# Will this change to a Trainium2 kernel pass its check?

The kernel runs 3 model parts in a row (f5, fnetb, gmlpl) on the 8 cores of one Trainium2 chip. It is written with Tile and Bass and kept as a source tree under src/, which a build step joins into one file. The check builds it, runs it in the instruction-level simulator with the race detector on, and compares the outputs with a reference. The source before the change passes.

## The change

~~~diff
--- a/src/f5/config.py
+++ b/src/f5/config.py
@@ -5,6 +5,6 @@
 EPS = 1e-6
 SCALE = 0.125
 PER_CORE = D // CORES
-WARM_FIRST, WARM_TURN, WARM_MIX, WARM_NORM, WARM_TOKENS = 16, 24, 8, 9, 10
-WARM_STEP = 5
+WARM_FIRST, WARM_TURN, WARM_MIX, WARM_NORM, WARM_TOKENS = 16, 24, 8, 8, 10
+WARM_STEP = 3
 
--- a/src/f5/front.py
+++ b/src/f5/front.py
@@ -27,9 +27,9 @@
     first.scale_by_act(2)
     first.scale(1)
     first.scale(3)
-    modulate.add_one(nc, s, early)
     first.finish(4)
     spread = rope.spread(nc, s, b)
+    added = modulate.add_one(nc, s, early)
     first.scale(5)
     first.scale(4)
     s.wait(nc.tensor, early.ready)
@@ -38,6 +38,7 @@
         first.turn(a)
         if n:
             warm(nc, arena, consts, 0, n, cols=128, at=SPARE)
+    s.wait(nc.vector, added)
     mod = modulate.total(nc, s, b, consts, arena.bank(1, modulate.NEAR, at=SPARE), b.near, 0, early.col("b_mod", 0, modulate.NEAR))
     last = first.turn(4, {1: mod})
     s.at(last, *arena.banks(0))
--- a/src/f5/modulate.py
+++ b/src/f5/modulate.py
@@ -25,7 +25,7 @@
     for m in (1, 4):
         col = early.col("b_mod", 8 * m, KD)
         last = nc.gpsimd.tensor_scalar_add(col, col, 1.0)
-    s.up("pool", last)
+    return s.up("pool", last)
 def total(nc, s, b, consts, out, every, first, bias):
     n = every.shape[1]
     for u in range(n):
--- a/src/f5/rope.py
+++ b/src/f5/rope.py
@@ -13,7 +13,7 @@
     marks = []
     for t, two in enumerate((b.cos2, b.sin2)):
         src = b.cs[:, t, :, :].unsqueeze(3).unsqueeze(2).broadcast_to([128, KT, 2, 32, 2])
-        marks.append(s.up("pool", nc.gpsimd.tensor_copy(two[:, :, :].rearrange("p a (h i u) -> p a h i u", h=2, u=2), src)))
+        marks.append(s.up("act", nc.scalar.copy(two[:, :, :].rearrange("p a (h i u) -> p a h i u", h=2, u=2), src)))
     return marks
 def turn(nc, arena, s, b, consts, marks):
     for t, two in enumerate((b.cos2, b.sin2)):
@@ -22,8 +22,8 @@
             out = spare(arena, 2 + 3 * t + a // 2)[:, (a % 2) * 128 : (a % 2) * 128 + 128]
             last = nc.tensor.transpose(out, two[:, 2 * (2 - a // 2) + a % 2, :], consts.eye)
     s.up("pe", last)
-    s.keep(b.cs[:, :, :, :], by="pool")
-    s.keep(b.cos2[:, :, :], b.sin2[:, :, :], by="pe pool")
+    s.keep(b.cs[:, :, :, :], by="act")
+    s.keep(b.cos2[:, :, :], b.sin2[:, :, :], by="pe act")
 def take(nc, arena, s, b, bank, free=None):
     t, j = (bank - 2) // 3, (bank - 2) % 3
     dst = (b.cosT, b.sinT)[t][:, :].rearrange("p (c b i) -> p b c i", b=BLOCKS, i=BLOCK)[:, j]
--- a/src/fnetb/config.py
+++ b/src/fnetb/config.py
@@ -4,5 +4,5 @@
 KH = KD // 2
 EPS = 1e-6
 HALF_D = D // 2
-WARM_MIX, WARM_NORM, WARM_END, WARM_STEP, WARM_SHARE, WARM_SPREAD = (12, 14), 3, 8, 4, 4, 5
+WARM_MIX, WARM_NORM, WARM_END, WARM_STEP, WARM_SHARE, WARM_SPREAD = (6, 14), 3, 8, 4, 4, 5
 
--- a/src/fnetb/stages.py
+++ b/src/fnetb/stages.py
@@ -36,7 +36,7 @@
         if i == 0:
             stream.together(vectors.load(f, ins, 1))
             stream.hold()
-            stream.load(weights[0][6:] + up[:2] + down[:1])
+            stream.load(weights[0][6:] + up[:2])
             stream.hold(2)
             stream.load(up[2:])
             fed(k, i)
@@ -58,9 +58,9 @@
                 vectors.spread(nc, arena, s, f, consts)
             keep_warm(nc, arena, sections, consts, 6, WARM_SPREAD)
             stream.hold()
-            stream.load(down[1:2])
+            stream.load(down[:1])
             stream.hold(2)
-            stream.load(down[2:])
+            stream.load(down[1:])
             value_weights(stream, g, ins, me)
             small_loads(stream, g, own, ins, me)
             stream.hold(3)
~~~

## Review

The change moves add_one after rope.spread in src/f5/front.py, moves two copies to the scalar engine in rope.py, and shifts loads in fnetb. What stands around add_one, spread and the waits in front.py?

~~~text
$ cat -n src/f5/front.py | sed -n '1,80p'
1	from src.common.warm import warm
2	from src.f5 import modulate, rope
3	from src.f5.config import WARM_FIRST, WARM_TURN
4	from src.f5.ln1 import FirstNorm
5	SPARE = 384
6	def near(nc, arena, s, b, consts):
7	    consts.fill(nc, s)
8	    out = arena.bank(0, modulate.NEAR, at=SPARE)
9	    s.wait(nc.tensor, modulate.silu_cond(nc, s, b, consts, arena.bank16(1, 1, at=2 * SPARE)))
10	    mark = modulate.product(nc, s, b, b.w_near, modulate.NEAR, out)
11	    modulate.rows(nc, s, consts, b.near_part, arena.bank(1, 128, rows=modulate.NEAR, at=SPARE), b.near_rows, modulate.copy(nc, s, out, b.near_part, mark))
12	    s.keep(b.w_near[:, :], b.silu16[:, :], b.cond[:, :], by="pe act")
13	    s.keep(b.half[:, :], b.silu[:, :], b.near_rows[:, :], by="act")
14	    s.keep(b.near_part[:, :], *arena.banks(0), by="pe act")
15	def run(nc, arena, s, b, consts, early):
16	    turned = early.transpose(nc, s, arena.bank16(0, early.n, at=2 * SPARE + 32), consts)
17	    first = FirstNorm(nc, arena, s, b, consts)
18	    first.stats(0)
19	    first.stats_by_act(1)
20	    early.copy(nc, s, turned)
21	    first.stats(2)
22	    first.scale_by_act(0)
23	    first.stats(3)
24	    first.finish(1)
25	    first.stats_by_act(4)
26	    first.stats(5)
27	    first.scale_by_act(2)
28	    first.scale(1)
29	    first.scale(3)
30	    modulate.add_one(nc, s, early)
31	    first.finish(4)
32	    spread = rope.spread(nc, s, b)
33	    first.scale(5)
34	    first.scale(4)
35	    s.wait(nc.tensor, early.ready)
36	    warm(nc, arena, consts, 0, WARM_FIRST, cols=128, at=SPARE)
37	    for a, n in ((0, WARM_TURN), (1, 2), (3, 2), (5, 2), (2, 0)):
38	        first.turn(a)
39	        if n:
40	            warm(nc, arena, consts, 0, n, cols=128, at=SPARE)
41	    mod = modulate.total(nc, s, b, consts, arena.bank(1, modulate.NEAR, at=SPARE), b.near, 0, early.col("b_mod", 0, modulate.NEAR))
42	    last = first.turn(4, {1: mod})
43	    s.at(last, *arena.banks(0))
44	    rope.turn(nc, arena, s, b, consts, spread)
45	    first.keep()
46	    s.at(mod, b.mod[:, :])
47	    s.keep(b.near[:, :, :], consts.raw[:, :], consts.all[:, :], *arena.banks(*range(2, 8)), by="pe")
48	    s.keep(early.rows[:, :], early.cols[:, :], by="pe act dve pool")
~~~

The change has rope.spread signal the act semaphore and rope.turn keep its tiles by act. What else in rope.py reads or writes cs, cos2 and sin2?

~~~text
$ cat -n src/f5/rope.py | sed -n '1,60p'
1	from concourse import mybir
2	from src.f5.config import BLOCK, BLOCKS, CORES, KT, T
3	ALU, ACTF = mybir.AluOpType, mybir.ActivationFunctionType
4	HALF = T // 2
5	BY_DVE = (2, 3)
6	def by_position(x):
7	    return x.rearrange("p (c b i) -> p c b i", b=BLOCKS, i=BLOCK)
8	def by_row(x):
9	    return x.rearrange("p (b c i) -> p c b i", b=BLOCKS, i=BLOCK)
10	def spare(arena, bank):
11	    return arena.bank16(bank, 256, at=768)
12	def spread(nc, s, b):
13	    marks = []
14	    for t, two in enumerate((b.cos2, b.sin2)):
15	        src = b.cs[:, t, :, :].unsqueeze(3).unsqueeze(2).broadcast_to([128, KT, 2, 32, 2])
16	        marks.append(s.up("pool", nc.gpsimd.tensor_copy(two[:, :, :].rearrange("p a (h i u) -> p a h i u", h=2, u=2), src)))
17	    return marks
18	def turn(nc, arena, s, b, consts, marks):
19	    for t, two in enumerate((b.cos2, b.sin2)):
20	        s.wait(nc.tensor, marks[t])
21	        for a in range(KT):
22	            out = spare(arena, 2 + 3 * t + a // 2)[:, (a % 2) * 128 : (a % 2) * 128 + 128]
23	            last = nc.tensor.transpose(out, two[:, 2 * (2 - a // 2) + a % 2, :], consts.eye)
24	    s.up("pe", last)
25	    s.keep(b.cs[:, :, :, :], by="pool")
26	    s.keep(b.cos2[:, :, :], b.sin2[:, :, :], by="pe pool")
27	def take(nc, arena, s, b, bank, free=None):
28	    t, j = (bank - 2) // 3, (bank - 2) % 3
29	    dst = (b.cosT, b.sinT)[t][:, :].rearrange("p (c b i) -> p b c i", b=BLOCKS, i=BLOCK)[:, j]
30	    src = spare(arena, bank).rearrange("p (c i) -> p c i", c=CORES)
31	    if bank in BY_DVE:
32	        return s.up("dve", nc.vector.tensor_copy(dst, src))
33	    s.wait(nc.scalar, free)
34	    return s.up("act", nc.scalar.copy(dst, src))
~~~

The change has modulate.add_one return its mark. What do add_one and total in modulate.py touch, and which waits do they set?

~~~text
$ cat -n src/f5/modulate.py | sed -n '1,70p'
1	from concourse import mybir
2	from src.f5.config import KD
3	ALU, ACTF = mybir.AluOpType, mybir.ActivationFunctionType
4	NEAR, FAR = 2 * KD, 4 * KD
5	ROWS = 16
6	def silu_cond(nc, s, b, consts, out):
7	    s.wait(nc.tensor, consts.filled)
8	    s.wait(nc.scalar, s.up("pe", nc.tensor.transpose(out, b.cond[:, :], consts.ones[0:1, 0:1])))
9	    s.up("act", nc.scalar.activation(b.silu[:, :], out, ACTF.Tanh, scale=0.5))
10	    s.wait(nc.scalar, s.up("act", nc.scalar.activation(b.half[:, :], out, ACTF.Identity, scale=0.5)))
11	    return s.up("act", nc.scalar.activation(b.silu16[:, :], b.silu[:, :], ACTF.Identity, bias=b.half[:, :], scale=b.half[:, :]))
12	def product(nc, s, b, w, n, out):
13	    for j in range(n):
14	        last = nc.tensor.matmul(out[:, j : j + 1], w[:, j * 128 : (j + 1) * 128], b.silu16[:, :], start=True, stop=True)
15	    return s.up("pe", last)
16	def copy(nc, s, out, part, mark):
17	    s.wait(nc.scalar, mark)
18	    return s.up("act", nc.scalar.copy(part[:, :], out))
19	def rows(nc, s, consts, part, turned, dst, copied):
20	    s.wait(nc.tensor, copied)
21	    s.wait(nc.scalar, s.up("pe", nc.tensor.transpose(turned, part[:, :], consts.eye32)))
22	    return s.up("act", nc.scalar.copy(dst[:, :], turned))
23	def add_one(nc, s, early):
24	    s.wait(nc.gpsimd, early.ready)
25	    for m in (1, 4):
26	        col = early.col("b_mod", 8 * m, KD)
27	        last = nc.gpsimd.tensor_scalar_add(col, col, 1.0)
28	    s.up("pool", last)
29	def total(nc, s, b, consts, out, every, first, bias):
30	    n = every.shape[1]
31	    for u in range(n):
32	        last = nc.tensor.matmul(out[:, ROWS * u : ROWS * (u + 1)], every[:, u, :], consts.stack32, start=True, stop=True)
33	    s.wait(nc.vector, s.up("pe", last))
34	    return s.up("dve", nc.vector.tensor_tensor(b.mod[:, first : first + ROWS * n], out, bias, ALU.add))
35	def turn(nc, s, b, consts, out, mark):
36	    s.wait(nc.tensor, mark)
37	    s.wait(nc.scalar, s.up("pe", nc.tensor.transpose(out, b.mod[:, :], consts.eye32)))
38	    s.keep(b.mod[:, :], consts.raw[:, :], by="pe dve")
39	    return s.up("act", nc.scalar.copy(b.modT[:, :], out), b.modT[:, :])
40	def gates(nc, arena, s, b, consts):
41	    for i, m in enumerate((2, 5)):
42	        for h in range(2):
43	            out = arena.bank(2 * i + h, 512, rows=b.gates.shape[0])
44	            for c in range(4):
45	                one = consts.eye32[0:48, 8 * m + 4 * h + c : 8 * m + 4 * h + c + 1].broadcast_to([48, b.gates.shape[0]])
46	                last = nc.tensor.matmul(out[:, c * 128 : (c + 1) * 128], one, b.modT[:, :], start=True, stop=True)
47	            engine, line, move = ((nc.scalar, "act", nc.scalar.copy), (nc.vector, "dve", nc.vector.tensor_copy))[h]
48	            s.wait(engine, s.up("pe", last))
49	            s.up(line, move(b.gates[:, i, h * 512 : (h + 1) * 512], out))
50	    s.keep(b.modT[:, :], consts.raw[:, :], by="pe")
51	    s.keep(b.gates[:, :, :], *arena.banks(*range(4)), by="pe act dve")
~~~

The change moves down[:1] from one load group to a later one in src/fnetb/stages.py. What order of loads and holds stands there?

~~~text
$ cat -n src/fnetb/stages.py | sed -n '1,80p'
1	from src.common.exchange import open_to, share_tokens, stored_by_first, to_first, to_sibling
2	from src.common.warm import Pulse, keep_warm
3	from src.fnetb import layer as fnet
4	from src.fnetb import norm2, vectors
5	from src.fnetb.config import WARM_END, WARM_MIX, WARM_SHARE, WARM_SPREAD, WARM_STEP
6	from src.gmlpl.loads import other_weights, small_loads, value_weights
7	from src.outputs import y0_moves, y0_stores
8	def crossed(recv, part):
9	    return [(recv[0:64, :], part[64:, :]), (recv[64:, :], part[0:64, :])]
10	def fed(k, i):
11	    with k.sections.open(f"fed{i}", "pe act dve pool") as s:
12	        fnet.fed(k.nc, k.arena, s, k.f, k.cols, k.consts, i, k.stream)
13	    keep_warm(k.nc, k.arena, k.sections, k.consts, 2, WARM_END)
14	def run(k, me):
15	    nc, tc, arena, sections, stream, consts, ins, outs = k.nc, k.tc, k.arena, k.sections, k.stream, k.consts, k.ins, k.outs
16	    b, f, g, cols, own, weights = k.b, k.f, k.g, k.cols, k.own, k.weights
17	    for h in range(2):
18	        nc.vector.tensor_copy(f.xp[0:64, 384 * h : 384 * h + 384], b.y[h][0:64, :])
19	    up, down = weights[1][:3], weights[1][3:]
20	    stream.hold()
21	    stream.load(weights[0][5:6])
22	    for i in range(2):
23	        y0 = (b.y0[:, :, :],) if i == 0 else ()
24	        with open_to(tc, *(r[:, :] for r in f.mixr), *y0, sems=4 if i == 0 else 3, tied=False, stream="pair") as cc:
25	            for n, y in enumerate((*b.y, b.y_rest) if i == 0 else ()):
26	                nc.gpsimd.tensor_copy(b.y_all[:, 384 * n : 384 * n + y.shape[1]], y[:, :])
27	            with sections.open(f"mixed{i}", "pe act dve") as s:
28	                fnet.mixed(nc, arena, s, f, consts, i, stream)
29	            if i == 0:
30	                with sections.open("vectors0", "pe act") as s:
31	                    vectors.spread(nc, arena, s, f, consts)
32	            keep_warm(nc, arena, sections, consts, 4, WARM_MIX[i])
33	            to_sibling(tc, cc, [crossed(f.mixr[h], f.mixp[h]) for h in range(2)])
34	            if i == 0:
35	                to_first(tc, cc, y0_moves(b), 3, counted=False)
36	        if i == 0:
37	            stream.together(vectors.load(f, ins, 1))
38	            stream.hold()
39	            stream.load(weights[0][6:] + up[:2] + down[:1])
40	            stream.hold(2)
41	            stream.load(up[2:])
42	            fed(k, i)
43	        with open_to(tc, *(r[:, :] for r in f.recv), sems=3, tied=False, stream="pair") as cc:
44	            if i == 1:
45	                fed(k, i)
46	            to_sibling(tc, cc, [crossed(f.recv[h], f.part[h]) for h in range(2)])
47	        if i == 0:
48	            with open_to(tc, f.x1[:, :, :], sems=2) as cc:
49	                with sections.open("between", "pe dve pool") as s:
50	                    pulse = Pulse(nc, arena, s, consts, 0, WARM_STEP)
51	                    pulse.end(norm2.second_norm(nc, s, f, consts, 0, [x[:, :] for x in f.nx16], stream, pulse), WARM_SHARE)
52	                share_tokens(tc, cc, f.x1, [x[0:64, :] for x in f.nx16])
53	                stream.behind_sends(sections, consts)
54	                stored_by_first(tc, y0_stores(outs[0], b))
55	                with sections.open("residual", "pool") as s:
56	                    norm2.residual(nc, s, f)
57	            with sections.open("vectors1", "pe act") as s:
58	                vectors.spread(nc, arena, s, f, consts)
59	            keep_warm(nc, arena, sections, consts, 6, WARM_SPREAD)
60	            stream.hold()
61	            stream.load(down[1:2])
62	            stream.hold(2)
63	            stream.load(down[2:])
64	            value_weights(stream, g, ins, me)
65	            small_loads(stream, g, own, ins, me)
66	            stream.hold(3)
67	            other_weights(stream, g, ins, me)
~~~

The diff shows the names s.up, s.keep and s.wait without their definitions. In which files of src are these helpers and the stream's hold and load defined?

~~~text
$ grep -rnE 'def (up|keep|wait|at|hold|load|together|spread|warm|keep_warm|free|scale_by_act)\b' src
src/common/warm.py:1:def warm(nc, arena, consts, bank, n, cols=400, at=0):
src/common/warm.py:6:def keep_warm(nc, arena, sections, consts, bank, n, **where):
src/common/section.py:6:    def up(self, line, ins, *final):
src/common/section.py:14:    def wait(self, engine, *marks):
src/common/section.py:18:    def at(self, mark, *tensors):
src/common/section.py:20:    def keep(self, *tensors, by):
src/common/stream.py:8:    def load(self, loads, queue=None):
src/common/stream.py:15:    def together(self, loads, queue=None):
src/common/stream.py:33:    def hold(self, ahead=1):
src/common/columns.py:10:    def load(self, name, vector):
src/common/pieces.py:10:    def at(self, k, first, last):
src/common/pieces.py:22:    def at(self, k, first, last):
src/fnetb/vectors.py:3:def load(f, ins, i):
src/fnetb/vectors.py:6:def spread(nc, arena, s, f, consts):
src/fnetb/ffn.py:5:def up(nc, arena, s, f, cols, i, marks):
src/build.py:158:def load(name):
src/f5/rope.py:12:def spread(nc, s, b):
src/f5/ffn.py:6:def up(nc, arena, s, b, cols, marks):
src/f5/ln1.py:32:    def scale_by_act(self, a):
src/f5/ln1.py:46:    def keep(self):
~~~

The grep puts up, wait, at and keep in src/common/section.py. The hazards are the marks on act, the completeness of total's wait on add_one, the tiles handed off by act, and down's load order. How does a section count and wait?

~~~text
$ cat -n src/common/section.py | sed -n '1,80p'
1	from contextlib import contextmanager
2	LINES = ("pe", "act", "dve", "pool", "dma")
3	class Section:
4	    def __init__(self, sems):
5	        self.sems, self.count, self.done, self.kept = sems, dict.fromkeys(sems, 0), {}, []
6	    def up(self, line, ins, *final):
7	        step = 16 if line == "dma" else 1
8	        self.count[line] += step
9	        ins.then_inc(self.sems[line], step)
10	        mark = (self.sems[line], self.count[line])
11	        if final:
12	            self.done.setdefault(mark, []).extend(final)
13	        return mark
14	    def wait(self, engine, *marks):
15	        for mark in marks:
16	            if mark is not None:
17	                engine.wait_ge(*mark)
18	    def at(self, mark, *tensors):
19	        self.done.setdefault(mark, []).extend(tensors)
20	    def keep(self, *tensors, by):
21	        self.kept.append((tensors, by))
22	    def close(self):
23	        for line, n in self.count.items():
24	            if n:
25	                self.done.setdefault((self.sems[line], n), [])
26	        for tensors, by in self.kept:
27	            for line in by.split():
28	                if self.count[line]:
29	                    self.done[(self.sems[line], self.count[line])].extend(tensors)
30	class Sections:
31	    def __init__(self, tc):
32	        self.tc, self.turn = tc, dict.fromkeys(LINES, 0)
33	        self.sems = {line: [tc.alloc_semaphore(f"{line}_{i}") for i in range(2)] for line in LINES}
34	    @contextmanager
35	    def open(self, name, lines):
36	        sems = {}
37	        for line in lines.split():
38	            sems[line] = self.sems[line][self.turn[line] % 2]
39	            self.turn[line] += 1
40	        s = Section(sems)
41	        with self.tc.tile_critical(name=name, done=s.done):
42	            yield s
43	            s.close()
~~~

The grep puts load, together and hold in src/common/stream.py. What does hold wait on, and does its count depend on the loads between holds?

~~~text
$ cat -n src/common/stream.py | sed -n '1,80p'
1	RING = 8
2	class Stream:
3	    def __init__(self, tc):
4	        self.tc, self.n = tc, 0
5	        self.ring = [tc.alloc_semaphore(f"load_{i}") for i in range(RING)]
6	        self.pace, self.steps = tc.alloc_semaphore("pace"), 0
7	        self.sent, self.sends = tc.alloc_semaphore("sent"), 0
8	    def load(self, loads, queue=None):
9	        queue = queue or self.tc.nc.sync
10	        for dst, src in loads:
11	            sem = self.ring[self.n % RING]
12	            with self.tc.tile_critical(name=f"load_{self.n}", done={(sem, 16): [dst.tensor.ap()]}):
13	                queue.dma_start(out=dst, in_=src).then_inc(sem, 16)
14	            self.n += 1
15	    def together(self, loads, queue=None):
16	        sem = self.ring[self.n % RING]
17	        whole = {dst.tensor.name: dst.tensor.ap() for dst, _ in loads}
18	        with self.tc.tile_critical(name=f"load_{self.n}", done={(sem, 16 * len(loads)): list(whole.values())}):
19	            for dst, src in loads:
20	                (queue or self.tc.nc.sync).dma_start(out=dst, in_=src).then_inc(sem, 16)
21	        self.n += 1
22	    def step(self, engine):
23	        engine.nop().then_inc(self.pace, 1)
24	        self.steps += 1
25	    def behind_sends(self, sections, consts):
26	        self.sends += 1
27	        with sections.open("sent", "pool") as s:
28	            s.up("pool", self.tc.nc.gpsimd.memset(consts.minus_half[:, :], -0.5))
29	            self.tc.nc.gpsimd.nop().then_inc(self.sent, 1)
30	            s.keep(consts.minus_half[:, :], by="pool")
31	        with self.tc.tile_critical(name=f"behind_{self.sends}", done={}):
32	            self.tc.nc.sync.wait_ge(self.sent, self.sends)
33	    def hold(self, ahead=1):
34	        with self.tc.tile_critical(name=f"hold_{self.steps + ahead}", done={}):
35	            self.tc.nc.sync.wait_ge(self.pace, self.steps + ahead)
36	def chunks(w):
37	    return w.rearrange("(k p) n -> p k n", p=128)
~~~

The read of front.py showed FirstNorm calls on both sides of add_one and spread. Which engines do stats, scale, finish and turn use in src/f5/ln1.py, and which marks do they wait on?

~~~text
$ cat -n src/f5/ln1.py | sed -n '1,75p'
1	from src.common.norm import ACTF, ALU, Norm
2	from src.f5.config import D, EPS, KD, KT
3	class FirstNorm:
4	    def __init__(self, nc, arena, s, b, consts):
5	        self.nc, self.arena, self.s, self.b, self.consts = nc, arena, s, b, consts
6	        self.known, self.ready, self.shift, self.squares = [None] * KT, [None] * KT, [None] * KT, None
7	    def stats(self, a):
8	        nc, s, b = self.nc, self.s, self.b
9	        norm = Norm(nc, s, EPS, b.stats6[:, a, :, :], b.mv6[:, a, :], b.rstd6[:, a, :], self.consts.minus_half[:, :])
10	        for j in range(2):
11	            norm.part(j, b.x[a][:, j * 512 : (j + 1) * 512])
12	        norm.finish()
13	        self.known[a], self.shift[a] = norm.ready, (b.mv6[:, a, 0:1], ALU.subtract)
14	    def stats_by_act(self, a):
15	        nc, s, b = self.nc, self.s, self.b
16	        total, minus = b.mv6[:, a, 0:1], b.nbias6[:, a, :]
17	        s.wait(nc.scalar, self.squares)
18	        s.wait(nc.scalar, s.up("act", nc.scalar.activation(b.junk[:, :], b.x[a], ACTF.Identity, accum_out=total)))
19	        s.wait(nc.scalar, s.up("act", nc.scalar.activation(minus, total, ACTF.Identity, scale=-1.0 / D)))
20	        self.squares = s.up("act", nc.scalar.activation(b.junk[:, :], b.x[a], ACTF.Square, bias=minus, accum_out=b.mv6[:, a, 1:2]))
21	        self.shift[a] = (minus, ALU.add)
22	    def finish(self, a):
23	        nc, s, b = self.nc, self.s, self.b
24	        var = b.mv6[:, a, 1:2]
25	        s.wait(nc.vector, self.squares)
26	        s.wait(nc.gpsimd, s.up("dve", nc.vector.tensor_scalar(var, var, 1.0 / D, EPS, ALU.mult, ALU.add)))
27	        self.known[a] = s.up("pool", nc.gpsimd.tensor_tensor(b.rstd6[:, a, :], var, self.consts.minus_half[:, :], ALU.pow))
28	    def scale(self, a):
29	        nc, s, b, (shift, op) = self.nc, self.s, self.b, self.shift[a]
30	        s.wait(nc.vector, self.known[a])
31	        self.ready[a] = s.up("dve", nc.vector.tensor_scalar(b.x[a], b.x[a], shift, b.rstd6[:, a, :], op, ALU.mult))
32	    def scale_by_act(self, a):
33	        nc, s, b = self.nc, self.s, self.b
34	        bias = b.nbias6[:, a, :]
35	        s.wait(nc.vector, self.known[a])
36	        s.wait(nc.scalar, s.up("dve", nc.vector.tensor_scalar(bias, self.shift[a][0], -1.0, b.rstd6[:, a, :], ALU.mult, ALU.mult)))
37	        self.ready[a] = s.up("act", nc.scalar.activation(b.x[a], b.x[a], ACTF.Identity, bias=bias, scale=b.rstd6[:, a, :]))
38	    def turn(self, a, busy={}):
39	        nc, s, b = self.nc, self.s, self.b
40	        s.wait(nc.tensor, self.ready[a])
41	        for k in sorted(range(KD), key=lambda k: k in busy):
42	            s.wait(nc.tensor, busy.get(k))
43	            out = self.arena.bank16(k, 128, at=a * 128)
44	            last = nc.tensor.transpose(out, b.x[a][:, k * 128 : (k + 1) * 128], self.consts.eye)
45	        return s.up("pe", last)
46	    def keep(self):
47	        b = self.b
48	        self.s.keep(*b.x.all(), b.junk[:, :], b.stats6[:, :, :, :], b.mv6[:, :, :], b.rstd6[:, :, :], b.nbias6[:, :, :], self.consts.minus_half[:, :], by="pe act dve pool")
~~~

stream.py showed hold counting from stream.steps, and stages.py takes mixed and fed from src/fnetb/layer.py. What does layer.py do before and after its vector step?

~~~text
$ cat -n src/fnetb/layer.py | sed -n '1,70p'
1	from src.common.norm import Norm
2	from src.common.warm import Pulse, warm
3	from src.fnetb import ffn, mix, norm1, partial
4	from src.fnetb.config import EPS, WARM_NORM, WARM_STEP
5	def mixed(nc, arena, s, f, consts, i, stream):
6	    x, x_own = f.x[i], (f.xp, f.x2)[i]
7	    mix.over_features(nc, arena, s, f, x_own, mix.over_tokens(nc, arena, s, f, x, stream))
8	    s.keep(x_own[:, :], f.z[:, :], by="dve")
9	    s.keep(x[:, :, :], f.ct[:, :, :, :], f.uT[:, :, :], f.cosd[:, :, :], f.sind[:, :, :], *arena.banks(0, 2, 6), by="pe act dve")
10	def fed(nc, arena, s, f, cols, consts, i, stream):
11	    norm = Norm(nc, s, EPS, f.stats[:, :, :], f.mv[:, :], f.rstd[:, :], consts.minus_half[:, :])
12	    pulse = Pulse(nc, arena, s, consts, 2, WARM_STEP)
13	    for h in range(2):
14	        partial.arrive(nc, s, f, h, f.mixr, norm, pulse)
15	    stream.step(nc.vector)
16	    warm(nc, arena, consts, 2, WARM_NORM)
17	    marks, res = norm1.first_norm(nc, arena, s, f, cols, consts, i, norm)
18	    hidden = ffn.up(nc, arena, s, f, cols, i, marks)
19	    ffn.down(nc, arena, s, f, i, hidden, res)
20	    s.keep(f.xT[:, :, :], *f.up[i].all(), *f.down[i].all(), f.hT[:, :, :], cols.cols[:, :], consts.all[:, :], *arena.banks(*range(8)), by="pe act dve")
21	    s.keep(f.z[:, :], f.zn[:, :], f.res[:, :], f.stats[:, :, :], f.mv[:, :], f.rstd[:, :], f.nbias[:, :], f.ga[:, :], f.bab[:, :],
22	           f.mixr[0][:, :], f.mixr[1][:, :], consts.minus_half[:, :], by="act dve pool")
~~~

layer.py hands the stream to mix.over_tokens in src/fnetb/mix.py. When in the mixing is a tensor step issued, and how many times?

~~~text
$ cat -n src/fnetb/mix.py | sed -n '1,50p'
1	from src.fnetb import partial
2	from src.fnetb.config import HALF_D, KH, MINE, SLOTS
3	def over_tokens(nc, arena, s, f, x, stream):
4	    marks = []
5	    for k in range(KH):
6	        out = arena.bank(k, 2 * MINE)
7	        for j in range(SLOTS):
8	            last = nc.tensor.matmul(out, x[:, j, k * 128 : (k + 1) * 128], f.ct[:, j, :, :], start=j == 0, stop=j == SLOTS - 1)
9	        done = s.up("pe", last)
10	        if k == 0:
11	            stream.step(nc.tensor)
12	        if k % 2:
13	            s.wait(nc.vector, done)
14	            marks.append(s.up("dve", nc.vector.tensor_copy(f.uT[:, k, :], out)))
15	        else:
16	            s.wait(nc.scalar, done)
17	            marks.append(s.up("act", nc.scalar.copy(f.uT[:, k, :], out)))
18	    return marks
19	def over_features(nc, arena, s, f, x_own, marks):
20	    for h in range(2):
21	        at = slice(h * HALF_D, (h + 1) * HALF_D)
22	        out = arena.bank(6 + h, HALF_D)
23	        for k in range(KH):
24	            if h == 0:
25	                s.wait(nc.tensor, marks[k])
26	            for part, table in enumerate((f.cosd, f.sind)):
27	                last = nc.tensor.matmul(out, f.uT[:, k, part * MINE : (part + 1) * MINE], table[:, k, at], start=k + part == 0, stop=k == KH - 1 and part == 1)
28	        partial.leave(nc, s, f, h, out, s.up("pe", last), f.mixp, x_own)
~~~

section.py hands its done map to tc.tile_critical. Where do docs/ state what a critical section waits on at entry?

~~~text
$ grep -rnE 'tile_critical|done=' docs
(library or docs, not printed)
~~~

The docs grep pointed to the done= lines 135 to 160 of docs/trainium-docs/programming-models/02-tile.md. What happens where a ring semaphore is used again while its load is in flight?

~~~text
$ cat -n docs/trainium-docs/programming-models/02-tile.md | sed -n '132,170p'
(library or docs, not printed)
~~~

The docs say Tile itself adds waits for outer tensors and for reused done semaphores. Does the changed kernel pass the check?

## Verdict

1. The change moves add_one behind rope.spread, puts the spread copies on nc.scalar, moves down[:1] behind a later hold, puts down[1:2] behind hold(2), and cuts warm counts.
2. b_mod: total (modulate.py 34) reads columns that add_one writes on gpsimd. Before, scale(4) waited on finish(4)'s later pool mark (ln1.py 27, 30). Now s.wait(nc.vector, added) covers it. add_one itself waits on early.ready. No cycle: finish(4) precedes it on gpsimd and needs only earlier work.
3. cos2 and sin2: rope.turn waits on the act marks, counted in issue order by one engine. In front.py the copies are the last act increments, so keep by act in section.py 26 to 29 covers cs and the copies.
4. down: the hold at stages.py 60 needs the tensor step of mix.py 11, which does not read down. hold(2) needs the vector step of layer.py 15, ahead of ffn.down.
5. Ring: the number of loads stays the same, and for a semaphore listed in done=, Tile holds back an increment made by the section's own core until the count of the section before is complete.
6. Weighing most and open: whether nc.scalar.copy takes a source of four free dimensions. No read line shows its limit; the same pattern passed on gpsimd, so it is likely accepted.

Forecast: passes.

## The check

~~~text
tile_stack_f5_fnetb_gmlpl.py: 47 modules, 1645 lines
Relative error of output 0 in the simulator: 2.421e-03
Relative error of output 1 in the simulator: 4.587e-03
Relative error of output 2 in the simulator: 6.136e-03
1 passed
~~~

## What the pass rests on

The changed kernel passed all three outputs, which also answers the open question on nc.scalar.copy: that pattern was accepted. Safety of the moved add_one rests on the new wait at front.py, since the gpsimd mark of finish(4) now comes before add_one. Does the check fail when that wait alone is taken out?

The wait on added in src/f5/front.py orders the gpsimd writes of add_one (b_mod columns 8 to 15, m = 1) before the vector read of b_mod columns 0 to 15 in modulate.total. Before the change, the vector engine got that order from scale(4), whose pool mark from finish(4) stood after add_one. Now add_one stands after finish(4), so no other pool mark awaited by the vector engine in front.run covers it, and Tile does not order the instructions of one section's body against each other. Without the wait the race detector should report the write and read of early.cols.

~~~diff
--- a/src/f5/front.py
+++ b/src/f5/front.py
@@ -38,7 +38,6 @@
         first.turn(a)
         if n:
             warm(nc, arena, consts, 0, n, cols=128, at=SPARE)
-    s.wait(nc.vector, added)
     mod = modulate.total(nc, s, b, consts, arena.bank(1, modulate.NEAR, at=SPARE), b.near, 0, early.col("b_mod", 0, modulate.NEAR))
     last = first.turn(4, {1: mod})
     s.at(last, *arena.banks(0))
~~~

Likely a data race: the build should pass, and the simulator should stop with a RaceCondition on the early columns tensor between the gpsimd tensor_scalar_add of add_one and the vector tensor_tensor of modulate.total.

~~~text
tile_stack_f5_fnetb_gmlpl.py: 47 modules, 1644 lines
E   concourse.bass_interp.WorkerRaceCondition: Worker process crashed during simulation: 1 (exit code 1), 4 (exit code 1), 5 (exit code 1), 6 (exit code 1), 7 (exit code 1)
E   Worker 1 raised bass_rust.RaceCondition: Single-core race (core 0)
E   READ(timed_kernel/early_cols_102) without proper synchronization with prior op WRITE(timed_kernel/early_cols_102) which is Pool instruction #15, but this READ is only synchronized with Pool instructions through #14.
E   Prior Instruction I-481 :  PL TensorScalarPtr wait:S[act_1]>=4 out=[dt.float32@timed_kernel/early_cols_102_set+8:[[51, 128], [1, 8]]] in=[dt.float32@timed_kernel/early_cols_102_set+8:[[51, 128], [1, 8]], 1] op0=AluOpType.add reverse0=False op1=AluOpType.bypass reverse1=False apply_transpose=False is_tensor_scalar_addr=False is_scalar_tensor_tensor=False is_tensor_tensor_scan=False negate_second_output=False  layer=timed_kernel
E   Current Instruction I-581 : DVE TensorTensor wait:S[pe_0]>=3 out=[dt.float32@timed_kernel/f5_mod_173_set:[[48, 128], [1, 16]]] in=[dt.float32@banks0_set+896:[[1024, 128], [1, 16]], dt.float32@timed_kernel/early_cols_102_set:[[51, 128], [1, 16]]] op=AluOpType.add  update:S[dve_1]++1 layer=timed_kernel
E   Prior WRITE AP: PhysicalAccessPattern(ap=[[51, 128], [1, 8]], offset=8, dtype=dt.float32, dynamic_ap_info=None, memref='timed_kernel/early_cols_102', memsetref='timed_kernel/early_cols_102_set', shape_register=None, bass_ap=None)
E   Current READ AP: PhysicalAccessPattern(ap=[[51, 128], [1, 16]], offset=0, dtype=dt.float32, dynamic_ap_info=None, memref='timed_kernel/early_cols_102', memsetref='timed_kernel/early_cols_102_set', shape_register=None, bass_ap=None)
E   Shadow view of prior WRITE:158
E   Shadow view of current READ:243
E   Prior Instruction Traceback:
E     File "test_sim_stack_f5_fnetb_gmlpl.py", line 1161, in test_tile_stack_f5_fnetb_gmlpl
E       _rtest()
E     File "test_sim_stack_f5_fnetb_gmlpl.py", line 867, in test_tile_stack_f5_fnetb_gmlpl
E       _ret = tile_stack_f5_fnetb_gmlpl_kernel(tc, ins, outs)
E     File "src/main.py:16, in tile_stack_f5_fnetb_gmlpl_kernel
E       schedule__run(tc, ins, outs)
E     File "src/schedule.py:37, in schedule__run
E       me = f5_stages__run(k)
E     File "src/f5/stages.py:17, in f5_stages__run
E       f5_front__run(nc, arena, s, b, consts, early)
E     File "src/f5/front.py:32, in f5_front__run
E       added = f5_modulate__add_one(nc, s, early)
E     File "src/f5/modulate.py:27, in f5_modulate__add_one
E       last = nc.gpsimd.tensor_scalar_add(col, col, 1.0)
E   Current Instruction Traceback:
E     File "test_sim_stack_f5_fnetb_gmlpl.py", line 1161, in test_tile_stack_f5_fnetb_gmlpl
E       _rtest()
E     File "test_sim_stack_f5_fnetb_gmlpl.py", line 867, in test_tile_stack_f5_fnetb_gmlpl
E       _ret = tile_stack_f5_fnetb_gmlpl_kernel(tc, ins, outs)
E     File "src/main.py:16, in tile_stack_f5_fnetb_gmlpl_kernel
E       schedule__run(tc, ins, outs)
E     File "src/schedule.py:37, in schedule__run
E       me = f5_stages__run(k)
E     File "src/f5/stages.py:17, in f5_stages__run
E       f5_front__run(nc, arena, s, b, consts, early)
E     File "src/f5/front.py:41, in f5_front__run
E       mod = f5_modulate__total(nc, s, b, consts, arena.bank(1, f5_modulate__NEAR, at=f5_front__SPARE), b.near, 0, early.col("b_mod", 0, f5_modulate__NEAR))
E     File "src/f5/modulate.py:34, in f5_modulate__total
E       return s.up("dve", nc.vector.tensor_tensor(b.mod[:, first : first + f5_modulate__ROWS * n], out, bias, f5_modulate__ALU.add))
E   caused by RuntimeError: in instruction I-581: OpDebugInfo(OpDebugInfoData { op_name: None, tensorizer_id: None, filename: Some("tile_stack_f5_fnetb_gmlpl.py"), lineno: Some(489), bass_funcname: Some("f5_modulate__total"), kernel_name: Some("test_tile_stack_f5_fnetb_gmlpl:timed_kernel"), 
E   (The other workers' errors are in this exception's `raised`, and on stderr.)
1 failed
~~~

## Why

In src/f5/front.py the change places modulate.add_one behind first.finish(4), so the pool mark that scale(4) awaits on the vector engine no longer covers its writes to the b_mod columns of early.cols. The new wait on added orders them before the read in modulate.total. With that wait alone removed, the race detector raised RaceCondition: the write was Pool instruction #15, and the read was synchronized only through #14. The runs do not isolate the scalar-engine copies in src/f5/rope.py, the moved down loads in src/fnetb/stages.py or the smaller warm counts; they passed together with the rest.

In these runs the b_mod read held where the vector engine had awaited a pool mark issued at or after add_one's last write, and raced where its awaited pool marks all came earlier.

Read before the verdict: src/f5/front.py:1-80, src/f5/rope.py:1-60, src/f5/modulate.py:1-70, src/fnetb/stages.py:1-80, src/common/section.py:1-80, src/common/stream.py:1-80, src/f5/ln1.py:1-75, src/fnetb/layer.py:1-70, src/fnetb/mix.py:1-50, docs/trainium-docs/programming-models/02-tile.md:132-170.
